# Will this change to a Trainium2 kernel pass its check?

The kernel runs 3 model parts in a row (ditl, mixerb, mamba370) on the 8 cores of one Trainium2 chip. It is written with Tile and Bass and kept as a source tree under src/, which a build step joins into one file. The check builds it, runs it in the instruction-level simulator with the race detector on, and compares the outputs with a reference. The source before the change passes.

## The change

~~~diff
--- a/src/ditl/plan.py
+++ b/src/ditl/plan.py
@@ -22,13 +22,13 @@
         r("d.mod5", (P, 1024), BF16, "d.attn", "d.ffn"),
         r("d.bv", (1, P), BF16, "start", "d.qkv"),
         r("d.bo", (1, 1024), BF16, "start", "d.proj"),
-        r("d.bdn", (1, 1024), BF16, "start", "m.tok1"),
+        r("d.bdn", (1, 1024), BF16, "start", "m.ch1"),
         r("d.wq", (P, 8, P), BF16, "start", "d.qkv"),
         r("d.wk", (P, 8, P), BF16, "start", "d.qkv"),
         r("d.wv", (P, 8, P), BF16, "start", "d.qkv"),
         r("d.wo", (P, 8, 1024), BF16, "start", "d.proj"),
         r("d.wup", (P, 8, 512), BF16, "start", "m.ch0"),
-        r("d.wdn", (P, 4, 1024), BF16, "start", "m.ch0"),
+        r("d.wdn", (P, 4, 1024), BF16, "start", "m.tok1"),
         r("d.st", (P, 4, 2, 6), F32, "start", "d.norm"),
         r("d.mv", (P, 4, 2), F32, "start", "d.norm"),
         r("d.rs", (P, 2, 4), F32, "start", "d.norm"),
@@ -45,16 +45,16 @@
         r("d.mixG", (P, 8, 64), BF16, "start", "d.proj"),
         r("d.rows", (64, 1024), BF16, "start", "d.attn"),
         r("d.xown", (P, 512), F32, "d.attn", "d.proj"),
-        r("d.x1", (P, 512), F32, "d.proj", "m.tok1"),
+        r("d.x1", (P, 512), F32, "d.proj", "m.ch1"),
         r("d.st2", (P, 2, 6), F32, "d.proj", "d.proj"),
         r("d.mv2", (P, 4), F32, "d.proj", "d.proj"),
         r("d.n2", (P, 512), BF16, "d.proj", "d.proj"),
         *(r(f"d.n2T{h}", (P, 8, 32), BF16, "d.proj", "d.ffn") for h in range(2)),
         *(r(f"d.h2G{h}", (P, 8, 8, 32), BF16, "start", last) for h, last in enumerate(("m.ch0", "d.ffn"))),
-        *(r(f"d.hid{h}", (P, 4, 256), BF16, "d.ffn", last) for h, last in enumerate(("m.ch0", "d.ffn"))),
-        *(r(f"d.part{h}{a}", (P, 1024), BF16, "d.ffn", last) for h, last in enumerate(("m.ch0", "d.out")) for a in range(2)),
-        *(r(f"d.partG{h}", (P, 2, 1024), BF16, "start", last) for h, last in enumerate(("m.tok1", "d.out"))),
-        r("d.y0", (P, 512), BF16, "d.out", "m.tok1"),
+        *(r(f"d.hid{h}", (P, 4, 256), BF16, "d.ffn", last) for h, last in enumerate(("m.tok1", "d.ffn"))),
+        *(r(f"d.part{h}{a}", (P, 1024), BF16, "d.ffn", last) for h, last in enumerate(("m.ch1", "d.out")) for a in range(2)),
+        *(r(f"d.partG{h}", (P, 2, 1024), BF16, "start", last) for h, last in enumerate(("m.ch1", "d.out"))),
+        r("d.y0", (P, 512), BF16, "d.out", "s.scan"),
         r("d.y0G", (P, 4, 2, 512), BF16, "start", "s.scan"),
     ]
 
--- a/src/mixerb/plan.py
+++ b/src/mixerb/plan.py
@@ -3,7 +3,7 @@
 from src.common.types import BF16, F32, P
 from src.mixerb.config import BLOCKS, COLS
 SMALL = "start"
-UP_SINCE, DOWN_SINCE = {0: "start", 1: "d.ffn"}, {0: "d.ffn", 1: "d.ffn"}
+UP_SINCE, DOWN_SINCE = {0: "start", 1: "d.ffn"}, {0: "d.proj", 1: "m.tok0"}
 def regions():
     r = Region
     out = [
@@ -12,7 +12,7 @@
     ]
     for n in BLOCKS:
         tok, ch = f"m.tok{n}", f"m.ch{n}"
-        out += vectors.regions(f"m.vec{n}", 21, SMALL, "m.tok0", ch)
+        out += vectors.regions(f"m.vec{n}", 21, SMALL, "m.tok1", ch)
         out += [
             r(f"m.g{n}", (P, COLS), BF16, SMALL, tok),
             r(f"m.b{n}", (P, COLS), BF16, SMALL, tok),
@@ -22,7 +22,7 @@
             r(f"m.wup{n}", (P, 6, 768), BF16, UP_SINCE[n], ch),
             r(f"m.wdn{n}", (P, 6, 768), BF16, DOWN_SINCE[n], ch),
             r(f"m.bdn{n}", (1, 768), BF16, SMALL, ch),
-            r(f"m.bc{n}", (P, 6), BF16, SMALL, "m.tok0"),
+            r(f"m.bc{n}", (P, 6), BF16, SMALL, "m.tok1"),
             r(f"m.bup{n}", (P, 6), F32, "d.ffn", ch),
             r(f"m.st{n}", (P, 2, 6), F32, tok, ch),
             r(f"m.mv{n}", (P, 4), F32, tok, tok),
--- a/src/schedule.py
+++ b/src/schedule.py
@@ -77,23 +77,23 @@
     mod.state_rows(ctx, 5, sb("d.mod2"))
     mod.columns(ctx, 6, sb("d.mod34"), 1)
     proj.own_rows(ctx, 3)
+    mod.all_rows(ctx, (4, 6), sb("d.mod5"))
 def ditl_feed_forward(ctx):
     nc, sb, ex = ctx.nc, ctx.sb, ctx.exchange
     ditl_loads.down(ctx, proj.project(ctx))
+    mixer_loads.down(ctx, 0)
     turned = norm_mid.normalize(ctx)
     norm_mid.send(ctx, turned, HIGH)
     norm_mid.send(ctx, turned, LOW)
-    mod.all_rows(ctx, (1, 2), sb("d.mod5"))
     vectors.columns(ctx, "s.vec", 6)
     mamba_prep.heads(ctx)
     nc.scalar.preload_act_table(ACT.Gelu_apprx_tanh)
-    warm.fill(ctx, 4)
+    warm.fill(ctx, 10)
     begun = warm.fill(ctx, 1, sb("d.h2G1")[:, 0].rearrange("p k t -> p (k t)"))
     up.up(ctx, HIGH, (0, 1, 2, 3), (0, 1, 2, 3))
     ditl_out.fold(ctx)
     mamba_prep.taps(ctx)
-    mixer_loads.down(ctx, 0, begun)
-    mixer_loads.up(ctx, 1)
+    mixer_loads.up(ctx, 1, begun)
     down.down(ctx, HIGH, ((0, 0), (0, 1), (1, 0), (1, 1)), (4, 5, 6, 0))
     for a in range(2):
         down.send(ctx, HIGH, a)
@@ -110,26 +110,26 @@
         gather.rows(ctx, f"x{n}", xG, xb)
         gather.normalize(ctx, n, x)
         if n == 0:
-            up.up(ctx, LOW, (1, 2), (2,))
-        else:
-            warm.fill(ctx, 6)
+            up.up(ctx, LOW, (1,), (2,))
+        else:
+            down.down(ctx, LOW, ((1, 1),), (2,))
+            for a in range(2):
+                down.send(ctx, LOW, a)
+            ex.arrive("low")
         gather.rows(ctx, f"h{n}", hG, h)
-        ex.arrive(f"h{n}", block=n == 1)
+        ex.arrive(f"h{n}")
         ex.arrive(f"x{n}")
         if n == 0:
             ex.open({
                 "part0": [sb("m.partG0")], "low": [sb("d.partG0")], "x1": [sb("m.xG1")], "h1": [sb("m.hG1")],
                 "part1": [sb("m.partG1")], "y0": [sb("d.y0G")], "n": [sb("s.nG")],
             })
+            up.up(ctx, LOW, (2, 3), (2, 3))
+        else:
             mixer_prep.turn(ctx, 1, 4)
             mixer_prep.fold(ctx, 1, 4)
-            up.up(ctx, LOW, (3,), (2,))
-            down.down(ctx, LOW, ((0, 0),), (2,))
-        else:
-            ditl_out.finish(ctx, LOW, 2)
-            ditl_out.send(ctx)
             mamba_prep.weights(ctx)
-            warm.fill(ctx, 6, h[:])
+            warm.fill(ctx, 5, h[:])
         begun = warm.fill(ctx, 1, hG[:, 0, 0])
         token.up(ctx, n)
         banks = token.residual(ctx, n)
@@ -139,9 +139,11 @@
             mixer_loads.down(ctx, 1, begun)
             mamba_loads.weights(ctx)
             mamba_loads.out(ctx)
-            down.down(ctx, LOW, ((0, 1), (1, 0)), (2, 3))
-        else:
-            warm.fill(ctx, 8)
+            down.down(ctx, LOW, ((0, 0), (0, 1)), (2, 3))
+        else:
+            ditl_out.finish(ctx, LOW, 2)
+            ditl_out.send(ctx)
+            warm.fill(ctx, 3)
         channel.up(ctx, n)
         channel.quarter(ctx, n, banks)
         channel.down(ctx, n)
@@ -149,11 +151,8 @@
             nc.scalar.preload_act_table_set("natural_log_exp_and_others")
             warm.fill(ctx, 6, sb("m.part11")[:])
         else:
-            down.down(ctx, LOW, ((1, 1),), (2,))
-            for a in range(2):
-                down.send(ctx, LOW, a)
-            ex.arrive("low")
-            mamba_prep.skip(ctx, 2)
+            down.down(ctx, LOW, ((1, 0),), (2,))
+            mamba_prep.skip(ctx, 6)
         x = channel.fold(ctx, n)
         if n == 0:
             xb = sb("m.xb")
~~~

## Review

The diff moves several tile lifetimes in src/ditl/plan.py and src/mixerb/plan.py and reorders calls in src/schedule.py. Nothing has been read yet. This look starts from the schedule hunks: which calls surround the moved ones in the feed-forward and mixer functions, and at which points are the stage names such as m.tok1 and m.ch1 set?

~~~text
$ cat -n src/schedule.py | sed -n '84,163p'
84	    norm_mid.send(ctx, turned, HIGH)
85	    norm_mid.send(ctx, turned, LOW)
86	    mod.all_rows(ctx, (1, 2), sb("d.mod5"))
87	    vectors.columns(ctx, "s.vec", 6)
88	    mamba_prep.heads(ctx)
89	    nc.scalar.preload_act_table(ACT.Gelu_apprx_tanh)
90	    warm.fill(ctx, 4)
91	    begun = warm.fill(ctx, 1, sb("d.h2G1")[:, 0].rearrange("p k t -> p (k t)"))
92	    up.up(ctx, HIGH, (0, 1, 2, 3), (0, 1, 2, 3))
93	    ditl_out.fold(ctx)
94	    mamba_prep.taps(ctx)
95	    mixer_loads.down(ctx, 0, begun)
96	    mixer_loads.up(ctx, 1)
97	    down.down(ctx, HIGH, ((0, 0), (0, 1), (1, 0), (1, 1)), (4, 5, 6, 0))
98	    for a in range(2):
99	        down.send(ctx, HIGH, a)
100	    ex.arrive("part1")
101	    mixer_prep.turn(ctx, 0, 6)
102	    mixer_prep.fold(ctx, 0, 6)
103	    up.up(ctx, LOW, (0,), (2,))
104	    ditl_out.finish(ctx, HIGH, 1)
105	def mixer(ctx):
106	    nc, sb, ex = ctx.nc, ctx.sb, ctx.exchange
107	    x = xb = sb("d.y0")
108	    for n in range(2):
109	        hG, xG, h = sb(f"m.hG{n}"), sb(f"m.xG{n}"), sb(f"m.h{n}")
110	        gather.rows(ctx, f"x{n}", xG, xb)
111	        gather.normalize(ctx, n, x)
112	        if n == 0:
113	            up.up(ctx, LOW, (1, 2), (2,))
114	        else:
115	            warm.fill(ctx, 6)
116	        gather.rows(ctx, f"h{n}", hG, h)
117	        ex.arrive(f"h{n}", block=n == 1)
118	        ex.arrive(f"x{n}")
119	        if n == 0:
120	            ex.open({
121	                "part0": [sb("m.partG0")], "low": [sb("d.partG0")], "x1": [sb("m.xG1")], "h1": [sb("m.hG1")],
122	                "part1": [sb("m.partG1")], "y0": [sb("d.y0G")], "n": [sb("s.nG")],
123	            })
124	            mixer_prep.turn(ctx, 1, 4)
125	            mixer_prep.fold(ctx, 1, 4)
126	            up.up(ctx, LOW, (3,), (2,))
127	            down.down(ctx, LOW, ((0, 0),), (2,))
128	        else:
129	            ditl_out.finish(ctx, LOW, 2)
130	            ditl_out.send(ctx)
131	            mamba_prep.weights(ctx)
132	            warm.fill(ctx, 6, h[:])
133	        begun = warm.fill(ctx, 1, hG[:, 0, 0])
134	        token.up(ctx, n)
135	        banks = token.residual(ctx, n)
136	        token.down(ctx, n, banks)
137	        channel.normalize(ctx, n, banks)
138	        if n == 0:
139	            mixer_loads.down(ctx, 1, begun)
140	            mamba_loads.weights(ctx)
141	            mamba_loads.out(ctx)
142	            down.down(ctx, LOW, ((0, 1), (1, 0)), (2, 3))
143	        else:
144	            warm.fill(ctx, 8)
145	        channel.up(ctx, n)
146	        channel.quarter(ctx, n, banks)
147	        channel.down(ctx, n)
148	        if n:
149	            nc.scalar.preload_act_table_set("natural_log_exp_and_others")
150	            warm.fill(ctx, 6, sb("m.part11")[:])
151	        else:
152	            down.down(ctx, LOW, ((1, 1),), (2,))
153	            for a in range(2):
154	                down.send(ctx, LOW, a)
155	            ex.arrive("low")
156	            mamba_prep.skip(ctx, 2)
157	        x = channel.fold(ctx, n)
158	        if n == 0:
159	            xb = sb("m.xb")
160	            nc.scalar.copy(xb[:], x[:, 0:384])
161	    return x
162	def mamba(ctx, x):
163	    nc, sb, ex = ctx.nc, ctx.sb, ctx.exchange
~~~

Lines 105 to 161 give the old order: in round 0 ex.open, then turn and fold for block 1; finish LOW and send before token.up in round 1. They do not show where stages are set. The change moves ex.arrive("low") from round 0 into round 1 and drops block=n == 1 from ex.arrive on h. From ctx.exchange: which counts and waits do open, arrive and block set?

~~~text
$ cat -n src/common/exchange.py | sed -n '1,80p'
1	from src.common.types import CORES
2	GROUP = [list(range(CORES))]
3	class Exchange:
4	    def __init__(self, tc):
5	        self.tc, self.block, self.cc = tc, None, None
6	        self.channels, self.counts = {}, {}
7	    def open(self, channels):
8	        self.close()
9	        outs = [tile[:] for tiles in channels.values() for tile in tiles]
10	        self.block = self.tc.collective(replica_groups=GROUP, shared_outs=outs, sems=len(channels))
11	        self.cc = self.block.__enter__()
12	        self.channels = {name: (self.cc.sems[i], tiles) for i, (name, tiles) in enumerate(channels.items())}
13	        self.counts = dict.fromkeys(channels, 0)
14	    def close(self):
15	        if self.block:
16	            self.block.__exit__(None, None, None)
17	            self.block = self.cc = None
18	    def gather(self, name, dst, src, pattern, **sizes):
19	        self._send(name, dst, src, sizes, repeat=pattern)
20	    def scatter(self, name, dst, src, pattern, **sizes):
21	        self._send(name, dst, src, sizes, rearrange=pattern)
22	    def _send(self, name, dst, src, sizes, **how):
23	        self.counts[name] += self.cc.remote_dma_broadcast_einops(dst, src, remote_sem=self.channels[name][0], sizes=sizes or None, **how)
24	    def arrive(self, name, block=False):
25	        sem, tiles = self.channels[name]
26	        return self.cc.wait_inc(sem, self.counts[name], acquire=[t[:] for t in tiles], block_collective=block)
~~~

exchange.py lines 7 to 26 answer: open closes the prior collective and gives each name one semaphore and a count; arrive hands wait_inc the count sent so far and the tiles as acquire, and passes block on as block_collective. What that flag blocks was not shown. From the parameter name in line 26: where does the library define block_collective and wait_inc?

~~~text
$ grep -rnE 'block_collective|def wait_inc|def collective|def remote_dma_broadcast_einops' lib/concourse
(library or docs, not printed)
~~~

exchange.py lines 24 to 26 leave the meaning of the block flag to the library. The moved calls and the shifted lifetimes touch many places. From the names in the diff hunks: which lines over the whole of src define finish, send, turn, fold, skip, down and up, which call arrive, open or close, and where are stages and regions handled?

~~~text
$ grep -rnE 'ex\.(arrive|open|close)|exchange\.|def (finish|send|turn|fold|skip|down|up|residual|weights|quarter|all_rows|fill|rows|out|normalize)\(|\.stage\(|class (Region|Arena)|STAGES|banks? ?=|psum' src
src/ditl/down.py:2:def down(ctx, half, pieces, banks):
src/ditl/down.py:7:        def fill(bank):
src/ditl/down.py:13:    banks = [ctx.bank(b, name="down") for b in banks]
src/ditl/down.py:16:def send(ctx, half, a):
src/ditl/down.py:17:    ctx.exchange.scatter("part1" if half else "low", ctx.sb(f"d.partG{half}")[:, a], ctx.sb(f"d.part{half}{a}")[:], "R (S i) c -> S (R i) c")
src/ditl/norm_in.py:14:def normalize(ctx):
src/ditl/norm_in.py:25:    bank = ctx.bank(3 + k % 4, (P, 512), BF16, "xT")
src/ditl/mod.py:16:    ctx.exchange.gather(name, ctx.sb("d.modg" + name[-1])[:, at : at + 2048], ctx.sb("d.modrow")[0:128:32, c, :], "R g f -> S R (g f)")
src/ditl/mod.py:41:def all_rows(ctx, banks, dst):
src/ditl/norm_mid.py:4:def normalize(ctx):
src/ditl/norm_mid.py:11:    banks = [ctx.bank(4 + half, (P, 2, P), BF16, "n2T") for half in range(2)]
src/ditl/norm_mid.py:15:def send(ctx, banks, half):
src/ditl/norm_mid.py:24:    ctx.exchange.gather(f"h2{half}", ctx.sb(f"d.h2G{half}")[:], n2T[:], "R p k t -> S p R k t")
src/ditl/norm_mid.py:25:    ctx.exchange.arrive(f"h2{half}", block=half == HIGH)
src/ditl/up.py:3:def up(ctx, half, tiles, banks):
src/ditl/up.py:7:        def fill(bank):
src/ditl/scores.py:7:        bank = ctx.bank(S_BANKS[h][m], name="s")
src/ditl/scores.py:15:        bank = ctx.bank(T_BANKS[h][n], name="sT")
src/ditl/loads.py:41:def up(ctx):
src/ditl/loads.py:43:def down(ctx, hold):
src/ditl/attend.py:10:def turn(ctx):
src/ditl/attend.py:12:    bank = ctx.bank(0, (P, 4, P), BF16, "mixT")
src/ditl/attend.py:19:def send(ctx):
src/ditl/attend.py:20:    ctx.exchange.scatter("mix", ctx.sb("d.mixG")[:], ctx.sb("d.mixT")[:], "R p (S t) -> S p R t")
src/ditl/attend.py:21:    ctx.exchange.arrive("mix")
src/ditl/qkv.py:17:    def finish(self):
src/ditl/out.py:3:def fold(ctx):
src/ditl/out.py:19:def finish(ctx, half, bank):
src/ditl/out.py:24:def send(ctx):
src/ditl/out.py:26:        ctx.exchange.gather("y0", ctx.sb("d.y0G")[:, :, j, :], ctx.sb("d.y0")[64 * j : 64 * j + 64, :], "R (a i) c -> S (R i) a c", a=4)
src/ditl/out.py:27:    ctx.exchange.arrive("y0")
src/mixerb/channel.py:5:def normalize(ctx, n, x):
src/mixerb/channel.py:13:def up(ctx, n):
src/mixerb/channel.py:16:    bank = ctx.bank(HT_BANK, (P, 6, P), BF16, "hT")
src/mixerb/channel.py:23:        def fill(bank):
src/mixerb/channel.py:29:    banks = [ctx.bank(b, (P, P), name="up") for b in UP_BANKS]
src/mixerb/channel.py:32:def quarter(ctx, n, x):
src/mixerb/channel.py:35:def down(ctx, n):
src/mixerb/channel.py:41:        def fill(bank):
src/mixerb/channel.py:47:    banks = [ctx.bank(b, name="dn") for b in DOWN_BANKS]
(106 lines in all)
~~~

The first grep pointed to lib/concourse/tile.py 607 to 806 and open_sends.py 656. The second, cut short at 40 of 106 lines, showed down.send sending on part1 or low and out.send arriving y0. Hazards to settle: the lost block on h1, the moved low arrival, shared SBUF bytes, shared banks. From arrive in exchange.py: what does an unblocked wait leave undone?

~~~text
$ cat -n lib/concourse/tile.py | sed -n '604,683p'
(library or docs, not printed)
~~~

tile.py 604 to 681 shows that a token holds a collective's ready signal, transfers and remote-wait markers in their order on Pool, that a marker on one of its own slots does not execute unless blocked, and that readiness has to be declared by acquire or acquire_for_writing; exchange.py line 23 passes no local_sem. The effect of block at src level stays open until the Pool order is read. From the plan hunks, whose regions name a first and last stage: how are addresses given out, and what refuses or orders overlap?

~~~text
$ cat -n src/common/arena.py | sed -n '1,70p'
1	from src.common.types import F32, P, PSUM, size_of
2	LIMIT = 207 * 1024
3	BANK = 2048
4	class Region:
5	    def __init__(self, name, shape, dtype, first, last):
6	        self.name, self.shape, self.dtype, self.first, self.last = name, list(shape), dtype, first, last
7	        n = size_of(dtype)
8	        for d in shape[1:]:
9	            n *= d
10	        self.bytes = (n + 63) // 64 * 64
11	        self.offset = None
12	def pack(regions, stages):
13	    index = {s: i for i, s in enumerate(stages)}
14	    placed, top = [], 0
15	    for r in sorted(regions, key=lambda r: -r.bytes):
16	        a, b = index[r.first], index[r.last]
17	        assert a <= b, r.name
18	        busy = sorted((q.offset, q.offset + q.bytes) for q in placed if index[q.first] <= b and a <= index[q.last])
19	        at = 0
20	        for lo, hi in busy:
21	            if at + r.bytes <= lo:
22	                break
23	            at = max(at, hi)
24	        r.offset = at
25	        placed.append(r)
26	        top = max(top, at + r.bytes)
27	    assert top <= LIMIT, f"the plan needs {top} bytes of SBUF"
28	    return top
29	class Arena:
30	    def __init__(self, sbuf, psum, regions, stages):
31	        self.sbuf, self.psum = sbuf, psum
32	        self.used = pack(regions, stages)
33	        self.regions = {r.name: r for r in regions}
34	        assert len(self.regions) == len(regions), "two regions with one name"
35	        self.tiles, self.count = {}, 0
36	    def __getitem__(self, name):
37	        if name not in self.tiles:
38	            r = self.regions[name]
39	            self.tiles[name] = self.sbuf.tile(r.shape, r.dtype, name=name.replace(".", "_"), tag=name, offset=r.offset)
40	        return self.tiles[name]
41	    def bank(self, index, shape=(P, 512), dtype=F32, name="bank"):
42	        self.count += 1
43	        tag = f"{name}{self.count}"
44	        return self.psum.tile(list(shape), dtype, name=tag, tag=tag, offset=index * BANK)
45	def open_pools(stack, tc):
46	    sbuf = stack.enter_context(tc.tile_pool(name="arena", bufs=1))
47	    psum = stack.enter_context(tc.tile_pool(name="banks", bufs=1, space=PSUM))
48	    return sbuf, psum
~~~

arena.py lines 12 to 27 place two regions together only when their stage intervals are disjoint, and lines 41 to 44 make a fresh PSUM tile at each bank call; total size stays open. From the moved LOW pieces on banks 2 and 3 and banks held over token.residual in schedule.py line 135: which banks does token.py hold and what does it read?

~~~text
$ cat -n src/mixerb/token.py | sed -n '1,60p'
1	from src.common import pe
2	from src.common.types import ACT
3	from src.mixerb.config import COLS
4	U_BANKS, X_BANKS = (0, 1, 2, 3, 4), (5, 6)
5	def up(ctx, n):
6	    nc, sb = ctx.nc, ctx.sb
7	    hG, u, w, vec = sb(f"m.hG{n}"), sb(f"m.u{n}"), sb(f"m.wtu{n}"), sb(f"m.vec{n}.cols")
8	    def step(f, j):
9	        def fill(bank):
10	            return pe.product(nc, bank[:, 0:COLS], [(w[:, a, 128 * f : 128 * f + 128], hG[:, a, j, :]) for a in range(2)])
11	        def empty(bank):
12	            return nc.scalar.activation(u[:, f, j], bank[:, 0:COLS], ACT.Gelu_apprx_tanh, bias=vec[:, f : f + 1])
13	        return fill, nc.scalar, empty
14	    banks = [ctx.bank(b, name="tu") for b in U_BANKS]
15	    ctx.pipeline.run(f"token_up{n}", [step(f, j) for f in range(3) for j in range(2)], banks, [hG, w, vec], [(u, 6)])
16	def residual(ctx, n):
17	    nc, sb = ctx.nc, ctx.sb
18	    banks = [ctx.bank(b, name="x") for b in X_BANKS]
19	    for j, bank in enumerate(banks):
20	        nc.tensor.matmul(bank[:, 0:COLS], sb(f"m.btd{n}")[:], sb("c.ones")[0:1, 0:COLS], start=True, stop=False)
21	        pe.product(nc, bank[:, 0:COLS], [(sb("m.sel")[:, a], sb(f"m.xG{n}")[:, a, j, :]) for a in range(2)], first=False, last=False)
22	    return banks
23	def down(ctx, n, banks):
24	    for j, bank in enumerate(banks):
25	        pe.product(ctx.nc, bank[:, 0:COLS], [(ctx.sb(f"m.wtd{n}")[:, f], ctx.sb(f"m.u{n}")[:, f, j, :]) for f in range(3)], first=False)
~~~

token.py lines 4 to 22 use banks 0 to 4 for up and hold banks 5 and 6 from residual on; they read m.wtu1, m.vec1.cols and m.btd1 in round 1. Lines 14 to 15 pass work to ctx.pipeline.run with readers and writers as tile lists, as up.up and down.down likely do. What counts and waits does src/common/stream.py set per stream?

~~~text
$ cat -n src/common/stream.py | sed -n '1,60p'
1	from concourse import mybir
2	RING = 8
3	class Stream:
4	    def __init__(self, tc):
5	        self.tc, self.nc, self.turn, self.ids = tc, tc.nc, 0, {}
6	        self.ring = [tc.alloc_semaphore(f"stream{i}") for i in range(RING)]
7	    def pid(self, engine):
8	        if engine not in self.ids:
9	            self.ids[engine] = engine.partition_id()
10	        return self.ids[engine]
11	    def burst(self, loads, queue=None, hold=None):
12	        queue, sem = queue or self.nc.sync, self.ring[self.turn % RING]
13	        self.turn += 1
14	        pieces = [piece for _, some in loads for piece in some]
15	        done = {(sem, 16 * len(pieces)): [tile[:] for tile, _ in loads]}
16	        with self.tc.tile_critical(name=f"burst{self.turn}", done=done) as section:
17	            for out, in_ in pieces:
18	                queue.dma_start(out=out, in_=in_).then_inc(sem, 16)
19	        if hold is not None:
20	            info = mybir.DependencyInfo(mybir.DependencyClass.Sync, mybir.DependencyReason.DATA)
21	            self.tc.add_manual_dep(section, hold.ins.name, info, reason="hold the stream")
~~~

stream.py lines 11 to 21 show each burst takes the next of 8 ring semaphores, with done at 16 per piece, and a hold only where passed. The change moves consumers of block 1 constants behind later bursts, and a burst eight turns after another takes the same semaphore, so it could meet an old wait. From burst in line 11: which calls over the whole of src make bursts, and in which order?

~~~text
$ grep -rnE 'burst\(|_loads\.|(^|[^_a-z])loads\.[a-z]+\(' src
src/ditl/loads.py:15:        burst([load])
src/ditl/loads.py:17:    burst([(rows, [
src/ditl/loads.py:23:    burst([(sb("d.w" + n), [(sb("d.w" + n)[:], ins["ditl_w_" + n][:, :].rearrange("(p k) f -> p k f", k=8))]) for n in ("q", "k", "v")])
src/ditl/loads.py:25:    burst([
src/ditl/loads.py:29:    burst([(sb("d.wmod25"), [(sb("d.wmod25")[:], wmod[:, 4:12])])])
src/ditl/loads.py:35:    ctx.stream.burst([(sb("d.wo"), [(sb("d.wo")[:], ctx.tiles(ins["ditl_w_o"][:, :]))])])
src/ditl/loads.py:36:    ctx.stream.burst([
src/ditl/loads.py:42:    ctx.stream.burst([(ctx.sb("d.wup"), [(ctx.sb("d.wup")[:], ctx.tiles(ctx.ins["ditl_w_up"][:, :]))])])
src/ditl/loads.py:44:    ctx.stream.burst([(ctx.sb("d.wdn"), [(ctx.sb("d.wdn")[:], ctx.tiles(ctx.ins["ditl_w_down"][:, :]))])], hold=hold)
src/mixerb/loads.py:22:    ctx.stream.burst([
src/mixerb/loads.py:28:    ctx.stream.burst([one(ctx, f"m.wdn{n}", ctx.tiles(ctx.ins[f"mixerb_w_c{n}down"][:, :]))], hold=hold)
src/schedule.py:29:    ditl_loads.first(ctx)
src/schedule.py:42:    ditl_loads.proj(ctx)
src/schedule.py:43:    ditl_loads.up(ctx)
src/schedule.py:44:    ctx.stream.burst(mamba_loads.small(ctx) + mixer_loads.small(ctx, 0) + mixer_loads.small(ctx, 1))
src/schedule.py:45:    mixer_loads.up(ctx, 0)
src/schedule.py:82:    ditl_loads.down(ctx, proj.project(ctx))
src/schedule.py:95:    mixer_loads.down(ctx, 0, begun)
src/schedule.py:96:    mixer_loads.up(ctx, 1)
src/schedule.py:139:            mixer_loads.down(ctx, 1, begun)
src/schedule.py:140:            mamba_loads.weights(ctx)
src/schedule.py:141:            mamba_loads.out(ctx)
src/common/stream.py:11:    def burst(self, loads, queue=None, hold=None):
src/mamba370/loads.py:15:    ctx.stream.burst([(ctx.sb("s.wo"), [(ctx.sb("s.wo")[:], ctx.tiles(ctx.ins["mamba370_w_o"][:, :]))])])
src/mamba370/loads.py:19:    ctx.stream.burst([
~~~

The grep lists bursts: ditl first, proj, up, small at schedule.py 44, mixer up, d.wdn, then m.wdn0, up for block 1, m.wdn1, mamba; the change keeps that order but drops the hold from m.wdn0. From mixerb/loads.py 22 and 28: do up and down accept the new arguments, and which banks and uses of x do channel, gather and prep in src/mixerb show?

~~~text
$ grep -rnE 'def (up|down|fold|turn|quarter|small)\(|hold|BANKS? ?=|_BANKS?, |ctx\.bank|x\[|in_=.*x|bank\[' src/mixerb
src/mixerb/channel.py:4:HT_BANK, UP_BANKS, DOWN_BANKS, FOLD_BANK = 4, (0, 1, 2, 3), (4, 0), 1
src/mixerb/channel.py:11:    nc.vector.tensor_scalar(h2[:, 0], x[0][:, 0:COLS], mw[:, 0:1], mw[:, 2:3], OP.subtract, OP.mult)
src/mixerb/channel.py:12:    nc.scalar.activation(h2[:, 1], x[1][:, 0:COLS], ACT.Identity, bias=mw[:, 3:4], scale=mw[:, 2:3])
src/mixerb/channel.py:13:def up(ctx, n):
src/mixerb/channel.py:16:    bank = ctx.bank(HT_BANK, (P, 6, P), BF16, "hT")
src/mixerb/channel.py:19:            nc.tensor.transpose(bank[:, 3 * j + b], sb(f"m.h2{n}")[:, j, 128 * b : 128 * b + 128], sb("c.ident")[:])
src/mixerb/channel.py:20:    nc.vector.tensor_copy(hT[:, 0:4], bank[:, 0:4])
src/mixerb/channel.py:21:    nc.vector.tensor_copy(hT[:, 4:6], bank[:, 4:6])
src/mixerb/channel.py:25:            return pe.product(nc, bank[:], pairs)
src/mixerb/channel.py:27:            return nc.scalar.activation(hid[:, f], bank[:], ACT.Gelu_apprx_tanh, bias=sb(f"m.bup{n}")[:, f : f + 1])
src/mixerb/channel.py:29:    banks = [ctx.bank(b, (P, P), name="up") for b in UP_BANKS]
src/mixerb/channel.py:32:def quarter(ctx, n, x):
src/mixerb/channel.py:34:        ctx.nc.vector.tensor_single_scalar(ctx.sb(f"m.xq{n}")[:, j], x[j][:, 0:COLS], 0.25, OP.mult)
src/mixerb/channel.py:35:def down(ctx, n):
src/mixerb/channel.py:42:            nc.tensor.matmul(bank[:, 0:COLS], sb("c.quarter")[:], bdn[:, j], start=True, stop=False)
src/mixerb/channel.py:43:            return pe.product(nc, bank[:, 0:COLS], [(hid[:, f], wdn[:, f, j]) for f in range(6)], first=False)
src/mixerb/channel.py:45:            return nc.vector.tensor_tensor(parts[j][:], bank[:, 0:COLS], xq[:, j], OP.add)
src/mixerb/channel.py:47:    banks = [ctx.bank(b, name="dn") for b in DOWN_BANKS]
src/mixerb/channel.py:53:def fold(ctx, n):
src/mixerb/channel.py:54:    bank = ctx.bank(FOLD_BANK, name="xx")
src/mixerb/channel.py:56:        ctx.nc.tensor.matmul(bank[64 * j : 64 * j + 64, 0:COLS], ctx.sb("f.mix")[:], ctx.sb(f"m.partG{n}")[:, j], start=True, stop=True)
src/mixerb/channel.py:59:    out, cols = ctx.bank(bank, name="xr"), ctx.sb(f"m.partG{n}")[:].rearrange("p j (b n) -> p b j n", n=128)
src/mixerb/loads.py:3:def small(ctx, n):
src/mixerb/loads.py:20:def up(ctx, n, hold=None):
src/mixerb/loads.py:26:    ], hold=hold)
src/mixerb/loads.py:27:def down(ctx, n, hold=None):
src/mixerb/loads.py:28:    ctx.stream.burst([one(ctx, f"m.wdn{n}", ctx.tiles(ctx.ins[f"mixerb_w_c{n}down"][:, :]))], hold=hold)
src/mixerb/token.py:4:U_BANKS, X_BANKS = (0, 1, 2, 3, 4), (5, 6)
src/mixerb/token.py:5:def up(ctx, n):
src/mixerb/token.py:10:            return pe.product(nc, bank[:, 0:COLS], [(w[:, a, 128 * f : 128 * f + 128], hG[:, a, j, :]) for a in range(2)])
src/mixerb/token.py:12:            return nc.scalar.activation(u[:, f, j], bank[:, 0:COLS], ACT.Gelu_apprx_tanh, bias=vec[:, f : f + 1])
src/mixerb/token.py:14:    banks = [ctx.bank(b, name="tu") for b in U_BANKS]
src/mixerb/token.py:18:    banks = [ctx.bank(b, name="x") for b in X_BANKS]
src/mixerb/token.py:20:        nc.tensor.matmul(bank[:, 0:COLS], sb(f"m.btd{n}")[:], sb("c.ones")[0:1, 0:COLS], start=True, stop=False)
src/mixerb/token.py:21:        pe.product(nc, bank[:, 0:COLS], [(sb("m.sel")[:, a], sb(f"m.xG{n}")[:, a, j, :]) for a in range(2)], first=False, last=False)
src/mixerb/token.py:23:def down(ctx, n, banks):
src/mixerb/token.py:25:        pe.product(ctx.nc, bank[:, 0:COLS], [(ctx.sb(f"m.wtd{n}")[:, f], ctx.sb(f"m.u{n}")[:, f, j, :]) for f in range(3)], first=False)
src/mixerb/out.py:8:        ctx.nc.sync.dma_start(out=ctx.outs[1][128 * a : 128 * a + 128, :], in_=ctx.sb("m.y1G")[:, a])
src/mixerb/prep.py:11:def turn(ctx, n, bank):
src/mixerb/prep.py:14:def fold(ctx, n, bank):
(43 lines in all)
~~~

mixerb/loads.py lines 20 and 27 accept hold on both calls, and channel.py lines 11, 12 and 34 read x banks in normalize and quarter, ahead of skip on bank 6. Mixer bursts are one each. The unheld m.wdn0 burst stays open: from the burst list in ditl/loads.py, which burst stands eight turns earlier on its ring semaphore, and which tiles wait there?

~~~text
$ cat -n src/ditl/loads.py | sed -n '5,46p'
5	    wmod = ins["ditl_w_mod"][:, :].rearrange("p (c f) -> p c f", f=512)
6	    tile = lambda m: (sb(f"d.in{m}"), [(sb(f"d.in{m}")[:], x[128 * m : 128 * m + 128, :])])
7	    for load in (
8	        (sb("d.condb"), [(sb("d.condb")[:], ins["ditl_cond"][:, :].rearrange("o (p f) -> (o p) f", f=1))]),
9	        tile(0),
10	        tile(1),
11	        (sb("d.wmod01"), [(sb("d.wmod01")[:], wmod[:, 0:4])]),
12	        tile(2),
13	        tile(3),
14	    ):
15	        burst([load])
16	    rows = sb("d.vec.rows")
17	    burst([(rows, [
18	        (rows[0:1, :], ctx.row("ditl_b_q")),
19	        (rows[1:2, :], ctx.row("ditl_b_k")),
20	        (rows[2:6, :], ctx.rows("ditl_b_up")),
21	        (rows[6:22, :], ins["ditl_b_mod"][3072:5120].rearrange("(o p) -> o p", p=128)),
22	    ]), (sb("d.bmodb"), [(sb("d.bmodb")[:], ins["ditl_b_mod"][0:2048].rearrange("(v p k) -> p v k", v=2, k=8))])])
23	    burst([(sb("d.w" + n), [(sb("d.w" + n)[:], ins["ditl_w_" + n][:, :].rearrange("(p k) f -> p k f", k=8))]) for n in ("q", "k", "v")])
24	    bmod = ins["ditl_b_mod"][:].rearrange("(o v p) -> o v p", o=1, p=1024)
25	    burst([
26	        (sb("d.bv"), [(sb("d.bv")[:], ctx.row("ditl_b_v"))]),
27	        (sb("d.bmod"), [(sb("d.bmod")[:, i], bmod[:, 2 + 3 * i]) for i in range(2)]),
28	    ])
29	    burst([(sb("d.wmod25"), [(sb("d.wmod25")[:], wmod[:, 4:12])])])
30	    ctx.stream.pid(ctx.nc.sync)
31	def proj(ctx):
32	    ins, sb = ctx.ins, ctx.sb
33	    own = ins["ditl_x"][:, :].rearrange("(a r) d -> a r d", a=4)
34	    pid = ctx.stream.pid(ctx.nc.sync)
35	    ctx.stream.burst([(sb("d.wo"), [(sb("d.wo")[:], ctx.tiles(ins["ditl_w_o"][:, :]))])])
36	    ctx.stream.burst([
37	        (sb("d.rows"), [(sb("d.rows")[:], own[:, bass.ds(pid * 16, 16), :])]),
38	        (sb("d.bo"), [(sb("d.bo")[:], ctx.row("ditl_b_o"))]),
39	        (sb("d.bdn"), [(sb("d.bdn")[:], ctx.row("ditl_b_down"))]),
40	    ])
41	def up(ctx):
42	    ctx.stream.burst([(ctx.sb("d.wup"), [(ctx.sb("d.wup")[:], ctx.tiles(ctx.ins["ditl_w_up"][:, :]))])])
43	def down(ctx, hold):
44	    ctx.stream.burst([(ctx.sb("d.wdn"), [(ctx.sb("d.wdn")[:], ctx.tiles(ctx.ins["ditl_w_down"][:, :]))])], hold=hold)
~~~

ditl/loads.py answers: counting from 0, d.bv with d.bmod is burst 8, d.wdn 15 and m.wdn0 16, so m.wdn0 shares its semaphore with burst 8; readers of those tiles were not shown. From prep.fold moved into round 1 and the literal m.tok0 ends in mixerb/plan.py: which tiles do prep and token read for block 1, and which regions still end at m.tok0?

~~~text
$ grep -rnE ', tok\)|"m\.(tok|ch0)|m\.(bc|btd|vec|wt[a-z]*|g|b|c)\{|vectors\.|_SINCE|transpose' src/mixerb
src/mixerb/channel.py:19:            nc.tensor.transpose(bank[:, 3 * j + b], sb(f"m.h2{n}")[:, j, 128 * b : 128 * b + 128], sb("c.ident")[:])
src/mixerb/plan.py:6:UP_SINCE, DOWN_SINCE = {0: "start", 1: "d.ffn"}, {0: "d.ffn", 1: "d.ffn"}
src/mixerb/plan.py:11:        r("m.sel", (P, 2, P), BF16, "start", "m.tok1"),
src/mixerb/plan.py:14:        tok, ch = f"m.tok{n}", f"m.ch{n}"
src/mixerb/plan.py:15:        out += vectors.regions(f"m.vec{n}", 21, SMALL, "m.tok0", ch)
src/mixerb/plan.py:17:            r(f"m.g{n}", (P, COLS), BF16, SMALL, tok),
src/mixerb/plan.py:18:            r(f"m.b{n}", (P, COLS), BF16, SMALL, tok),
src/mixerb/plan.py:19:            r(f"m.wtu{n}", (P, 2, 384), BF16, UP_SINCE[n], tok),
src/mixerb/plan.py:20:            r(f"m.wtd{n}", (P, 3, P), BF16, UP_SINCE[n], tok),
src/mixerb/plan.py:21:            r(f"m.btd{n}", (1, P), BF16, SMALL, tok),
src/mixerb/plan.py:22:            r(f"m.wup{n}", (P, 6, 768), BF16, UP_SINCE[n], ch),
src/mixerb/plan.py:23:            r(f"m.wdn{n}", (P, 6, 768), BF16, DOWN_SINCE[n], ch),
src/mixerb/plan.py:25:            r(f"m.bc{n}", (P, 6), BF16, SMALL, "m.tok0"),
src/mixerb/plan.py:28:            r(f"m.mv{n}", (P, 4), F32, tok, tok),
src/mixerb/plan.py:30:            r(f"m.c{n}", (P, COLS), F32, tok, tok),
src/mixerb/plan.py:31:            r(f"m.h{n}", (P, COLS), BF16, tok, tok),
src/mixerb/plan.py:32:            r(f"m.hG{n}", (P, 2, 2, COLS), BF16, "start", tok),
src/mixerb/plan.py:33:            r(f"m.xG{n}", (P, 2, 2, COLS), BF16, "start", tok),
src/mixerb/plan.py:34:            r(f"m.u{n}", (P, 3, 2, COLS), BF16, tok, tok),
src/mixerb/plan.py:44:        r("m.xb", (P, COLS), BF16, "m.ch0", "m.tok1"),
src/mixerb/loads.py:5:    rows, pieces = sb(f"m.vec{n}.rows"), []
src/mixerb/loads.py:17:        one(ctx, f"m.btd{n}", ctx.row(f"mixerb_b_td{n}")),
src/mixerb/loads.py:24:        one(ctx, f"m.wtu{n}", ctx.tiles(ins[f"mixerb_w_tu{n}"][:, :])),
src/mixerb/loads.py:25:        one(ctx, f"m.wtd{n}", ctx.tiles(ins[f"mixerb_w_td{n}"][:, :])),
src/mixerb/token.py:7:    hG, u, w, vec = sb(f"m.hG{n}"), sb(f"m.u{n}"), sb(f"m.wtu{n}"), sb(f"m.vec{n}.cols")
src/mixerb/token.py:20:        nc.tensor.matmul(bank[:, 0:COLS], sb(f"m.btd{n}")[:], sb("c.ones")[0:1, 0:COLS], start=True, stop=False)
src/mixerb/token.py:25:        pe.product(ctx.nc, bank[:, 0:COLS], [(ctx.sb(f"m.wtd{n}")[:, f], ctx.sb(f"m.u{n}")[:, f, j, :]) for f in range(3)], first=False)
src/mixerb/prep.py:12:    vectors.columns(ctx, f"m.vec{n}", bank)
src/mixerb/prep.py:13:    ctx.nc.vector.tensor_copy(ctx.sb(f"m.bc{n}")[:], ctx.sb(f"m.vec{n}.cols")[:, 9:15])
src/mixerb/prep.py:16:    vec, bc, wup = sb(f"m.vec{n}.cols"), sb(f"m.bc{n}"), sb(f"m.wup{n}")
src/mixerb/gather.py:9:    mv, c, h = sb(f"m.mv{n}"), sb(f"m.c{n}"), sb(f"m.h{n}")
src/mixerb/gather.py:12:    nc.vector.scalar_tensor_tensor(c[:], x[:, 0:COLS], mean, sb(f"m.g{n}")[:], OP.subtract, OP.mult)
src/mixerb/gather.py:13:    nc.vector.scalar_tensor_tensor(h[:], c[:], rstd, sb(f"m.b{n}")[:], OP.mult, OP.add)
~~~

The last grep answers: prep.py 12 to 16 touch m.vec1, m.bc1 and m.wup1; vec rows and bc still ended at m.tok0 and the diff moves both to m.tok1, while wup1 lasts to m.ch1. The readers of d.bv and d.bmod stay unread, as does the packed size. What result does the check give for the changed kernel?

## Verdict

1. The change moves LOW pieces and turn and fold of block 1 later, m.wdn0 and mod.all_rows earlier, and drops the block on h1.
2. SBUF: arena.py 18 lets regions share bytes when stage intervals are disjoint. prep.py 12 to 16 need m.vec1.rows, m.bc1 and m.wup1 in round 1; the first two are extended to m.tok1, and plan.py 22 keeps the third to m.ch1. d.wdn, d.hid0, d.part00, d.part01 and d.partG0 are extended too. The total against LIMIT (arena.py 27) and the stage list were not read: open.
3. Banks: token.py 18 holds 5 and 6; channel.py 11, 12 and 34 read them before skip takes bank 6. LOW pieces use 2 and 3 outside token.up and channel.up, so only ordinary turns likely follow.
4. Ring: loads.py order makes m.wdn0 burst 16, sharing with burst 8 (d.bv, d.bmod). Its hold is gone, but it is traced right after d.wdn, which is held by proj.project, and uses the same default queue, sync. The readers of burst 8 and the queue order were not read: open, likely earlier.
5. Exchange: exchange.py 12 gives low and h1 separate semaphores; low is sent before arrive and before finish. tile.py 604 to 615 keeps Pool markers ordered by token without the block; wait_inc itself is unread; the lost block is likely harmless.
6. The packed size weighs most and is open; likely it fits, so the kernel likely passes.

Forecast: passes.

## The check

~~~text
tile_stack_ditl_mixerb_mamba370.py: 44 modules, 1388 lines
Relative error of output 0 in the simulator: 2.562e-03
Relative error of output 1 in the simulator: 4.774e-03
Relative error of output 2 in the simulator: 6.508e-03
1 passed
~~~

## What the pass rests on

The kernel passed with output errors of at most 6.508e-03, so the m.wdn0 ring reuse and the packed size held in this check. The change moves ex.arrive("low") into round 1, where finish for LOW still comes after it, which makes that arrival a candidate guard. From ditl_out.finish in schedule.py: does it read d.partG0, and on which engine?

~~~text
$ cat -n src/ditl/out.py | sed -n '1,28p'
1	from src.common.types import OP
2	from src.ditl.config import HIGH
3	def fold(ctx):
4	    nc, sb = ctx.nc, ctx.sb
5	    for k in range(4):
6	        nc.vector.tensor_tensor(sb("d.wdn")[:, k], sb("d.wdn")[:, k], sb("d.mod5")[:], OP.mult)
7	    nc.vector.tensor_tensor(sb("d.bdn")[:], sb("d.bdn")[:], sb("d.mod5")[0:1, :], OP.mult)
8	def total(ctx, half, bank):
9	    nc, sb = ctx.nc, ctx.sb
10	    b = ctx.bank(bank, name="ff")
11	    src = sb(f"d.partG{half}")[:].rearrange("p a (b j n) -> p a j b n", j=2, n=128)
12	    bdn = sb("d.bdn")[:].rearrange("p (b j n) -> p j b n", j=2, n=128)
13	    for j in range(2):
14	        nc.tensor.matmul(b[64 * j : 64 * j + 64, :], sb("c.ones")[0:1, 0:64], bdn[:, j], start=True, stop=False)
15	    for a in range(2):
16	        for j in range(2):
17	            nc.tensor.matmul(b[64 * j : 64 * j + 64, :], sb("f.all")[:, 2 * half + a], src[:, a, j], start=False, stop=a == 1)
18	    return b
19	def finish(ctx, half, bank):
20	    nc, y0, x1 = ctx.nc, ctx.sb("d.y0"), ctx.sb("d.x1")
21	    b = total(ctx, half, bank)
22	    for rows in (slice(0, 128),) if half == HIGH else (slice(0, 32), slice(64, 96)):
23	        nc.vector.tensor_tensor(y0[rows, :], b[rows, :], x1[rows, :], OP.add)
24	def send(ctx):
25	    for j in range(2):
26	        ctx.exchange.gather("y0", ctx.sb("d.y0G")[:, :, j, :], ctx.sb("d.y0")[64 * j : 64 * j + 64, :], "R (a i) c -> S (R i) a c", a=4)
27	    ctx.exchange.arrive("y0")
28	def store(ctx):
~~~

out.py lines 11, 17 and 21 answer: finish reads d.partG0 for LOW in a nc.tensor matmul, then nc.vector adds d.x1 into d.y0 at line 23. Earlier lines of exchange.py make arrive pass d.partG0 as acquire. From wait_inc in tile.py 727: which later accesses does an unblocked wait order, and what happens to an access traced before it?

~~~text
$ cat -n lib/concourse/tile.py | sed -n '727,806p'
(library or docs, not printed)
~~~

tile.py 739 to 746 answers that later reads of an acquired buffer wait for the arrivals; the marker, here on one of the block's own slots, itself executes nothing by default. Those lines give no wait to an access traced before the marker. The guard chosen is ex.arrive("low") ahead of finish for LOW. What does the check report when the marker is traced just after that reader?

The change moves the sends on low and ex.arrive("low") into round 1 and finish for LOW, which already stood there, later in that round; the trace order stays sends, arrive, finish. The arrive makes the nc.tensor matmuls of out.py line 17 wait until the peers have written d.partG0. With the marker traced just after finish, the sends and the count stay as they are, but these reads carry no wait on the low semaphore. The peers' writes and the reads are then unordered, and the race detector should name a race on d.partG0; if the reads run early, unwritten bytes are likely reported instead.

~~~diff
--- a/src/schedule.py
+++ b/src/schedule.py
@@ -115,7 +115,6 @@
             down.down(ctx, LOW, ((1, 1),), (2,))
             for a in range(2):
                 down.send(ctx, LOW, a)
-            ex.arrive("low")
         gather.rows(ctx, f"h{n}", hG, h)
         ex.arrive(f"h{n}")
         ex.arrive(f"x{n}")
@@ -142,6 +141,7 @@
             down.down(ctx, LOW, ((0, 0), (0, 1)), (2, 3))
         else:
             ditl_out.finish(ctx, LOW, 2)
+            ex.arrive("low")
             ditl_out.send(ctx)
             warm.fill(ctx, 3)
         channel.up(ctx, n)
~~~

The build likely succeeds, and the run fails with a data race: RaceCondition between the remote writes of d.partG0 and the matmul reads in finish for LOW. A report of uninitialized bytes in d.partG0 is the less likely form.

~~~text
tile_stack_ditl_mixerb_mamba370.py: 44 modules, 1388 lines
E   concourse.bass_interp.WorkerRaceCondition: Worker process crashed during simulation: 1 (exit code 1), 2 (exit code 1), 3 (exit code 1), 4 (exit code 1), 5 (exit code 1), 6 (exit code 1), 7 (exit code 1), 8 (exit code 1)
E   Worker 1 raised bass_rust.RaceCondition: Multi-core race on d_partG0_1031: prior op issued by core 0, current op issued by core 0 (detected on core 0)
E   READ(d_partG0_1031) without proper synchronization with prior op WRITE(d_partG0_1031) that updates collective_1_88 to 34, but this READ only waited on collective_1_88 >= 32.
E   Prior Instruction I-1317 :  PL RemoteDMABroadcastHostgenTriggerAnt wait:S[DMAHOSTGEN2_88]>=64 out=[dt.bfloat16@d_partG0_1031_set:[[2048, 128], [1, 1024]]] in=[dt.bfloat16@d_part00_1144_set:[[1024, 128], [1, 1024]]] contiguous_bytes=2048 remote_sem=113 remote_sem_name=collective_1_88 local_sem_update=SyncUpdate(sync_type='semaphore', id=126, ant_name='DMAHOSTGEN2_88', update_mode='sem-add-imm', update_value=16, update_reg=None) src_stride_d=4194304 src_stride_i=262144 src_stride_j=0 dst_stride_s=4194304 dst_stride_i=262144 dst_stride_j=0 dim_i=16 dim_j=1 dst_shared=False cce=0 cce_dtype=0 replica_group_size=8 port_peer_only=False  layer=timed_kernel
E   Current Instruction I-1457 :  PE Matmult wait:S[DMAHOSTGEN2_88]>=80 out=[dt.float32@ff101_1454_set:[[512, 64], [1, 512]]] in=[dt.bfloat16@d_partG0_1031_set:[[2048, 128], [256, 4], [1, 128]], dt.bfloat16@f_all_197_set:[[256, 128], [1, 64]]] start_tensor_calc=False stop_tensor_calc=False tile_size=(128, 64) tile_position=(0, 0) ldweights=False  layer=timed_kernel
E   Prior WRITE AP: PhysicalAccessPattern(ap=[[2048, 16], [1, 1024]], offset=0, dtype=dt.bfloat16, dynamic_ap_info=None, memref='d_partG0_1031', memsetref='d_partG0_1031_set', shape_register=None, bass_ap=None)
E   Current READ AP: PhysicalAccessPattern(ap=[[2048, 128], [256, 4], [1, 128]], offset=0, dtype=dt.bfloat16, dynamic_ap_info=None, memref='d_partG0_1031', memsetref='d_partG0_1031_set', shape_register=None, bass_ap=None)
E   Shadow view of prior WRITE:1115
E   Shadow view of current READ:1263
E   Prior Instruction Traceback:
E     File "test_sim_stack_ditl_mixerb_mamba370.py", line 1161, in test_tile_stack_ditl_mixerb_mamba370
E       _rtest()
E     File "test_sim_stack_ditl_mixerb_mamba370.py", line 867, in test_tile_stack_ditl_mixerb_mamba370
E       _ret = tile_stack_ditl_mixerb_mamba370_kernel(tc, ins, outs)
E     File "src/main.py:5, in tile_stack_ditl_mixerb_mamba370_kernel
E       schedule__run(tc, ins, outs)
E     File "src/schedule.py:24, in schedule__run
E       schedule__mamba(ctx, schedule__mixer(ctx))
E     File "src/schedule.py:117, in schedule__mixer
E       ditl_down__send(ctx, ditl_config__LOW, a)
E     File "src/ditl/down.py:17, in ditl_down__send
E       ctx.exchange.scatter("part1" if half else "low", ctx.sb(f"d.partG{half}")[:, a], ctx.sb(f"d.part{half}{a}")[:], "R (S i) c -> S (R i) c")
E     File "src/common/exchange.py:21, in scatter
E       self._send(name, dst, src, sizes, rearrange=pattern)
E     File "src/common/exchange.py:23, in _send
E       self.counts[name] += self.cc.remote_dma_broadcast_einops(dst, src, remote_sem=self.channels[name][0], sizes=sizes or None, **how)
E     File "concourse/tile.py", line 989, in remote_dma_broadcast_einops
E     File "concourse/bass.py", line 830, in remote_dma_broadcast_einops
E   Current Instruction Traceback:
E     File "test_sim_stack_ditl_mixerb_mamba370.py", line 1161, in test_tile_stack_ditl_mixerb_mamba370
E       _rtest()
E     File "test_sim_stack_ditl_mixerb_mamba370.py", line 867, in test_tile_stack_ditl_mixerb_mamba370
E       _ret = tile_stack_ditl_mixerb_mamba370_kernel(tc, ins, outs)
E     File "src/main.py:5, in tile_stack_ditl_mixerb_mamba370_kernel
E       schedule__run(tc, ins, outs)
E     File "src/schedule.py:24, in schedule__run
E       schedule__mamba(ctx, schedule__mixer(ctx))
E     File "src/schedule.py:143, in schedule__mixer
...
E     File "src/ditl/out.py:17, in ditl_out__total
E       nc.tensor.matmul(b[64 * j : 64 * j + 64, :], sb("f.all")[:, 2 * half + a], src[:, a, j], start=False, stop=a == 1)
E   caused by RuntimeError: in instruction I-1457: OpDebugInfo(OpDebugInfoData { op_name: None, tensorizer_id: None, filename: Some("tile_stack_ditl_mixerb_mamba370.py"), lineno: Some(526), bass_funcname: Some("ditl_out__total"), kernel_name: Some("test_tile_stack_ditl_mixerb_mamba370:timed_kernel"), 
E   (The other workers' errors are in this exception's `raised`, and on stderr.)
1 failed
~~~

## Why

In the changed src/schedule.py, round 1 sends the LOW parts, calls ex.arrive("low"), and later calls ditl_out.finish for LOW, whose matmuls at src/ditl/out.py line 17 read d.partG0. The arrive passes d.partG0 as acquire (src/common/exchange.py line 26), and this version passed. With only the arrive moved just below finish, the build succeeded and the run ended in RaceCondition: a LOW send's write of d.partG0 updates collective_1_88 to 34, while the PE matmul had waited only for 32. The runs do not isolate the longer tile lifetimes, the dropped block on h1, or m.wdn0 without its hold. To carry away: with ex.arrive("low") traced between the LOW sends and finish for LOW the check passed, and with it traced after finish the read of d.partG0 raced with a LOW send's write.

Read before the verdict: src/schedule.py:84-163, src/common/exchange.py:1-80, lib/concourse/tile.py:604-683, src/common/arena.py:1-70, src/mixerb/token.py:1-60, src/common/stream.py:1-60, src/ditl/loads.py:5-46.
